# Will this change to a Trainium2 kernel pass its check?

The kernel runs 3 model parts in a row (eva02, sana, gemma270) on the 8 cores of one Trainium2 chip. It is written with Tile and Bass and kept as a source tree under src/, which a build step joins into one file. The check builds it, runs it in the instruction-level simulator with the race detector on, and compares the outputs with a reference. The source before the change passes.

## The change

~~~diff
--- a/src/common/env.py
+++ b/src/common/env.py
@@ -17,7 +17,7 @@
         self.rows = RowBias(tc, arena, "rows", "rows", 0, 2496, [
             ("e_b_down", 0, 0, e("b_down")), ("s_b_mdown", 0, 1344, s("b_mdown")), ("e_b_up", 32, 0, e("b_up")), ("s_b_v", 32, 1344, s("b_v")),
             ("e_b_o", 64, 0, e("b_o")), ("s_b_o", 64, 1344, s("b_o")), ("e_b_gate", 96, 0, e("b_gate")), ("s_b_k", 96, 1344, s("b_k"))])
-        self.expanded = None
+        self.expanded = self.h2 = self.normed = None
         self.sems, self.norms = {}, {n: scratch(arena, n, 4160 + 256 * i) for i, n in enumerate(NORMS)}
     def sem(self, name):
         if name not in self.sems:
--- a/src/eva02/attention.py
+++ b/src/eva02/attention.py
@@ -12,28 +12,30 @@
     pr.finish((K, 1))
     pr.turn((Q, 0))
     env.stream.pump(s, 14, after=(s.pe, pr.last))
-    pr.matmuls((V, 0), range(6))
+    pr.matmuls((V, 0), range(2))
     pr.turn((K, 1))
-    pr.finish((V, 0), range(6, 8))
-    pr.matmuls((Q, 1), range(4))
-    for u in ((K, 0), (K, 1), (Q, 0)):
+    pr.matmuls((V, 0), range(2, 5))
+    for u in ((K, 0), (Q, 0)):
         s.pe.wait(*pr.turned[u])
     mx.unit(0, 0, 0, [pr.read[K, 1]])
-    mx.unit(0, 1, 1, [pr.read[V, 0], pr.read[Q, 0]])
+    pr.finish((V, 0), range(5, 8))
+    mx.unit(1, 0, 1, [pr.read[V, 0], pr.read[Q, 0]])
+    pr.matmuls((Q, 1), range(4))
+    mx.unit(2, 0, 0)
     pr.finish((Q, 1), range(4, 8))
-    mx.unit(1, 0, 0)
-    pr.matmuls((V, 1), range(4))
+    mx.unit(3, 0, 1)
+    pr.matmuls((V, 1), range(3))
     pr.turn((Q, 1), on_pool=True)
-    mx.unit(1, 1, 1)
-    pr.finish((V, 1), range(4, 8))
+    s.pe.wait(*pr.turned[K, 1])
+    mx.unit(0, 1, 0)
+    pr.finish((V, 1), range(3, 8))
     env.stream.give(s, pr.load, pr.last)
     cache.load_values(env, s, t, s.pe, pr.last)
-    mx.unit(2, 0, 0)
+    mx.unit(1, 1, 1)
     pr.values(0, 6, pr.free[6])
-    mx.unit(2, 1, 1)
+    mx.unit(2, 1, 0)
     pr.values(1, 4, [pr.read[V, 1], pr.read[Q, 1]])
     s.pe.wait(*pr.free[7][0])
-    mx.unit(3, 0, 0)
     warm(7, 3)
     mx.unit(3, 1, 1)
     warm(7, 8)
@@ -57,7 +59,7 @@
     warm(7, 2)
     mix.divide(0, 2, end, on_act=False)
     end = mix.chunk(1, 3, rows, between=lambda r: warm(7, 3) if r == 1 else None)
-    warm(0, 8)
+    warm(0, 12)
     for i in range(2):
         s.hold_all([mix.s_read[i][0], (s.pe, s.pe.n)], env.arena.pairs[i])
     mix.divide(1, 3, end, on_act=True)
--- a/src/eva02/gate.py
+++ b/src/eva02/gate.py
@@ -1,11 +1,14 @@
 from src.common.ops import FN, MULT
 ORDER = (((0, 0), 2), ((0, 1), 3), ((1, 0), 0), ((1, 1), 1), ((0, 2), 2), ((1, 2), 3))
-def run(env, s, t):
+def products(env, s, t, loads, first, last):
     nc, ar, c = env.nc, env.arena, env.consts
-    a = s.act.sig(nc.scalar.copy(t["x2"][:], ar.pairs[0][:, :]))
-    s.hold(s.act, a, t["x2"])
-    loads, silu, hid, read, last = {}, {}, {}, {0: [(s.act, a)]}, {}
-    for n, ((tile, j), pair) in enumerate(ORDER):
+    silu, hid, read = {}, {}, {}
+    if first == 0:
+        s.act.wait(*env.normed)
+        a = s.act.sig(nc.scalar.copy(t["x2"][:], ar.pairs[0][:, :]))
+        s.hold(s.act, a, t["x2"], ar.pairs[0])
+    for n in range(first, last):
+        (tile, j), pair = ORDER[n]
         src, banks, done = t[("h2T", "h2T_par")[tile]], (2 * pair, 2 * pair + 1), []
         if j not in loads:
             loads[j] = [env.stream.take(s) for _ in range(2)]
@@ -15,13 +18,15 @@
             env.rows.open(c.ones, ar.bank(banks[i])[:, 0:448], ("e_b_gate", "e_b_up")[i], slice(j * 448, j * 448 + 448))
         for i in range(2):
             for k in range(8):
+                if first == 0:
+                    s.pe.wait(*env.h2[k])
                 v = nc.tensor.matmul(ar.bank(banks[i])[:, 0:448], src[:, k, :], loads[j][i][1][:, k, :], start=False, stop=k == 7)
             done.append(s.pe.sig(v))
             if tile:
                 env.stream.give(s, loads[j][i][0], done[i])
         out = t["hid"][:, tile, j * 448:j * 448 + 448]
         s.act.wait(s.pe, done[0])
-        if n > 2:
+        if n - 3 in hid:
             s.act.wait(s.dve, hid[n - 3])
         silu[n] = s.act.sig(nc.scalar.activation(out=t["silu"][:, n % 3], in_=ar.bank(banks[0])[:, 0:448], func=FN.Silu))
         s.dve.wait(s.pe, done[1])
@@ -29,11 +34,12 @@
         hid[n] = s.dve.sig(nc.vector.tensor_tensor(out=out, in0=ar.bank(banks[1])[:, 0:448], in1=t["silu"][:, n % 3], op=MULT))
         s.dve.wait(s.dve, hid[n])
         stat = s.dve.sig(nc.vector.bn_stats(out=t["stat"][:, tile, 6 * j:6 * j + 6], in_=out))
-        read[pair] = last[pair] = [(s.act, silu[n]), (s.dve, hid[n])]
-    for pair, readers in last.items():
-        for r in readers:
-            s.hold(*r, ar.pairs[pair])
-    s.hold(s.dve, stat, t["stat"], t["hid"])
-    nc.scalar.preload_act_table_set("abs_reciprocal_sqrt_and_small")
-    s.uses(t["h2T"], t["h2T_par"], t["silu"], c.half, env.rows.tile)
+        read[pair] = [(s.act, silu[n]), (s.dve, hid[n])]
+    for pair, readers in read.items():
+        s.hold_all(readers, ar.pairs[pair])
+    s.hold(s.dve, stat, t["stat"], t["hid"], t["silu"])
+def rest(env, s, t, loads):
+    products(env, s, t, loads, 2, 6)
+    env.nc.scalar.preload_act_table_set("abs_reciprocal_sqrt_and_small")
+    s.uses(t["h2T"], t["h2T_par"], env.consts.half, env.rows.tile)
 
--- a/src/eva02/hidden.py
+++ b/src/eva02/hidden.py
@@ -31,7 +31,7 @@
 def down_partner(env, s, t):
     nc, ar = env.nc, env.arena
     m, ready = scalars(env, s, t)
-    spin(nc, s, ar, 6, env.consts.ident, t["h2T"][:].rearrange("p a b -> p (a b)")[:, 0:512], 14, [])
+    spin(nc, s, ar, 6, env.consts.ident, t["h2T"][:].rearrange("p a b -> p (a b)")[:, 0:512], 7, [])
     par = turned(env, s, t, 1, m[1], ready[1], [4, 5], [], (s.act, s.dve))
     par.pair(0)
     par.pair(1)
--- a/src/eva02/layer.py
+++ b/src/eva02/layer.py
@@ -11,11 +11,11 @@
     ex.swap("mix", t["own"][:], t["mix"][:])
     env.stream.settle()
     with section("e_out") as s:
-        mlp_in.run(env, s, t)
+        loads = mlp_in.run(env, s, t)
     ex.to_partner("h_mlp", t["h2T_par"][:], t["h2T"][:])
     env.stream.settle()
     with section("e_gate") as s:
-        gate.run(env, s, t)
+        gate.rest(env, s, t, loads)
     ex.to_partner("stats", t["stat_par"][:], t["stat"][:])
     env.stream.settle()
     with section("e_down") as s:
--- a/src/eva02/mlp_in.py
+++ b/src/eva02/mlp_in.py
@@ -1,6 +1,7 @@
 from src.common.norm import RowNorm
 from src.common.turn import Turner
 from src.common.warm import spin
+from src.eva02.gate import products
 def open_residual(env, s, t):
     nc, ar, c = env.nc, env.arena, env.consts
     env.rows.wait(s)
@@ -36,10 +37,13 @@
     got = Turner(nc, s, ar, env.consts.ident, tiles, [2, 3, 6, 7], lanes=(s.act, s.dve)).all()
     for i, x in enumerate(got[1::2]):
         s.hold(*x, t["h2T"], ar.pairs[(1, 1, 3, 3)[i]])
-    s.hold(*q[3], pair)
+    env.h2, env.normed = got, q[3]
     nc.scalar.preload_act_table_set("silu_and_others")
 def run(env, s, t):
     open_residual(env, s, t)
     second_norm(env, s, t, out_projection(env, s, t))
+    loads = {}
+    products(env, s, t, loads, 0, 2)
     s.uses(t["own"], t["x_own"], t["xh_m"], env.consts.half, env.vec_a.cols, env.rows.tile)
+    return loads
 
--- a/src/eva02/own_norm.py
+++ b/src/eva02/own_norm.py
@@ -1,6 +1,6 @@
 import concourse.bass as bass
 from src.common.norm import RowNorm
-from src.common.ops import ADD
+from src.common.ops import ADD, MULT
 from src.common.warm import spin
 def loads(env, s, t, g):
     nc, c = env.nc, env.consts
@@ -56,11 +56,9 @@
     turn(1)
     statistics(3)
     env.vec_n.transpose(s, c.ident, ready, 7)
-    gains(env, s, t, 0, 2)
     turn(2)
-    gains(env, s, t, 2, 4)
     turn(3)
-    gains(env, s, t, 4, 8)
+    gains(env, s, t)
     done = biases(env, s, t)
     table(env, s, t, 0)
     table(env, s, t, 1)
@@ -80,12 +78,12 @@
     s.dve.wait(s.pe, p)
     s.uses(t["bias16"], env.stream.slot(0))
     return s.dve.sig(nc.vector.tensor_tensor(out=t["bias"][:], in0=ar.bank(6)[:, 0:3], in1=v.cols[:, 16:19], op=ADD))
-def gains(env, s, t, k0, k1):
+def gains(env, s, t):
     nc, v, w = env.nc, env.vec_n, env.stream.peek(0)
-    s.act.wait_dma(*env.stream.landed(0))
-    s.act.wait(s.dve, v.ready)
-    for k in range(k0, k1):
-        s.act.sig(nc.scalar.mul(t["w_gain"][:, :, k, :], w[:, :, k, :], v.cols[:, k:k + 1]))
+    s.dve.wait_dma(*env.stream.landed(0))
+    s.dve.wait(s.dve, v.ready)
+    for k in range(8):
+        s.dve.sig(nc.vector.tensor_scalar(out=t["w_gain"][:, :, k, :], in0=w[:, :, k, :], scalar1=v.cols[:, k:k + 1], scalar2=None, op0=MULT))
 def expand(env, s, t):
     nc = env.nc
     s.pool.wait_dma(env.sem("angles"), 64)
--- a/src/sana/layer.py
+++ b/src/sana/layer.py
@@ -11,9 +11,16 @@
     mx = attend.mix(env, s, t, q, bd)
     norm = mlp.out_projection(env, s, t, mx)
     free = cache.turn_keys(env, s, t, 3, [0, 1, 2])
-    mlp.second_norm(env, s, t, norm, free)
+    h2 = mlp.second_norm(env, s, t, norm, free)
+    mlp.keep_residual(env, s, t)
+    env.nc.scalar.preload_act_table_set("gelu_apprx_tanh_and_others")
+    up = []
+    own = mlp.up(env, s, t, 0, t["h2T_s"], up, (0, 1, 2), free + [h2[5]], False, h2)
+    s.hold(*own[7], env.arena.pairs[0])
+    s.hold(*own[11], env.arena.pairs[1], t["hidT_s"])
     s.uses(*(t[n] for n in ("xh_s", "hT_s", "every", "qT", "bd", "mix_s", "mixT", "rden", "y")))
     s.uses(env.consts.half, env.vec_b.cols, env.rows.tile)
+    return up
 def enter_section(env, t, ex, loads):
     with env.lanes.section("s_enter") as s:
         enter.run(env, s, t, hidden.down_own(env, s, t, loads))
@@ -21,27 +28,25 @@
     env.stream.settle()
 def attention_section(env, t, ex):
     with env.lanes.section("s_attention") as s:
-        attention(env, s, t)
+        up = attention(env, s, t)
     ex.to_partner("h2_s", t["h2T_s_par"][:], t["h2T_s"][:])
     env.stream.settle()
-def mlp_sections(env, t, ex):
+    return up
+def mlp_sections(env, t, ex, up):
     section, nc = env.lanes.section, env.nc
     with section("s_up") as s:
-        nc.scalar.preload_act_table_set("gelu_apprx_tanh_and_others")
-        up, down, x3 = [], [], mlp.keep_residual(env, s, t)
-        own = mlp.up(env, s, t, 0, t["h2T_s"], up, (0, 1, 2), [], False)
-        par = mlp.up(env, s, t, 1, t["h2T_s_par"], up, (3, 4, 5), [x3[2]], True)
-        done = mlp.down(env, s, t, 1, down, (6, 7, 0), par, False, [own[3]])
+        down = []
+        par = mlp.up(env, s, t, 1, t["h2T_s_par"], up, (4, 5, 6), [], True)
+        done = mlp.down(env, s, t, 1, down, (7, 0, 1), par, False, [])
         for n in range(3):
             cols, lane = slice(n * 384, n * 384 + 384), (s.dve, s.act, s.dve)[n]
             lane.wait(s.pe, done[n])
-            src = env.arena.bank((6, 7, 0)[n])[:, 0:384]
+            src = env.arena.bank((7, 0, 1)[n])[:, 0:384]
             v = lane.sig(nc.scalar.copy(t["part_s"][:, cols], src) if lane is s.act else nc.vector.tensor_copy(t["part_s"][:, cols], src))
             s.hold(lane, v, t["part_s"], env.arena.pairs[3], env.arena.pairs[0])
         nc.scalar.preload_act_table_set("abs_reciprocal_sqrt_and_small")
-        s.hold(*own[11], env.arena.pairs[1], env.arena.pairs[0])
-        s.hold(*par[11], env.arena.pairs[1], env.arena.pairs[2], t["hidT_s"])
-        s.uses(t["h2T_s"], t["h2T_s_par"], env.vec_b.cols)
+        s.hold(*par[11], env.arena.pairs[2], env.arena.pairs[3], t["hidT_s"])
+        s.uses(t["h2T_s_par"], env.vec_b.cols)
     ex.to_partner("part_s", t["part_s_in"][:], t["part_s"][:])
     env.stream.settle()
     with section("s_down") as s:
--- a/src/sana/mlp.py
+++ b/src/sana/mlp.py
@@ -21,21 +21,23 @@
     nc, ar, xh, v = env.nc, env.arena, t["xh_s"], env.vec_b
     q = [norm.apply(xh[:, n * 384:n * 384 + 384], ar.bank(5 + n)[:, 0:384]) for n in range(3)]
     tiles = [(xh[:, k * 128:k * 128 + 128], q[k // 3], v("s_g_m", k), v("s_b_m", k), t["h2T_s"][:, k, :]) for k in range(9)]
-    got = Turner(nc, s, ar, env.consts.ident, tiles, [3, 4, 0, 1, 2], free, lanes=(s.act, s.dve)).all()
-    s.hold(*q[2], ar.pairs[2], ar.pairs[3])
-    for i, bank in enumerate((3, 4, 0, 1, 2)):
-        s.hold(*got[min(2 * i + 1, 8)], ar.pairs[bank // 2], t["h2T_s"])
+    got = Turner(nc, s, ar, env.consts.ident, tiles, [3, 4, 2, 3, 4], free, lanes=(s.act, s.dve)).all()
+    s.hold_all(got[-3:], t["h2T_s"], ar.pairs[1], ar.pairs[2])
+    s.act.wait(*q[2])
+    return got
 def keep_residual(env, s, t):
     out = []
     for n in range(3):
         out.append((s.act, s.act.sig(env.nc.scalar.copy(t["x3"][:, n * 384:n * 384 + 384], env.arena.bank(5 + n)[:, 0:384]))))
-    s.hold(*out[2], t["x3"])
+    s.hold(*out[2], t["x3"], env.arena.pairs[2], env.arena.pairs[3])
     return out
-def up(env, s, t, tile, src, loads, banks, free, give):
+def up(env, s, t, tile, src, loads, banks, free, give, ready=()):
     nc, ar, v, got, width = env.nc, env.arena, env.vec_b, [], lambda m: 128 if m < 11 else 32
     for w in free:
         s.pe.wait(*w)
     for k in range(9):
+        for x in ready[k:k + 1]:
+            s.pe.wait(*x)
         if k % 2 == 0 and len(loads) < 5:
             loads.append(env.stream.take(s))
         w = loads[k // 2][1][:, k % 2]
--- a/src/schedule.py
+++ b/src/schedule.py
@@ -33,9 +33,9 @@
         ex = exchange.Exchange(env.tc, cc)
         sana_layer.enter_section(env, t, ex, eva02_layer.run(env, t, ex))
         y0.send(ex)
-        sana_layer.attention_section(env, t, ex)
+        up = sana_layer.attention_section(env, t, ex)
         y0.store(ex)
-        sana_layer.mlp_sections(env, t, ex)
+        sana_layer.mlp_sections(env, t, ex, up)
         y1.send(ex)
         y1.store(ex)
         gemma_layer.attention_section(env, t, ex)
~~~

## Review

No result has been printed yet; the diff moves work across sections in the eva02 and sana layers and reorders attention matmuls. Which files make up src/, so that the placement of tiles and the lane and hold helpers can be opened?

~~~text
$ wc -l src/*
    1 src/NAME
  206 src/build.py
   26 src/common/arena.py
   30 src/common/consts.py
   25 src/common/env.py
   39 src/common/exchange.py
   48 src/common/lanes.py
   28 src/common/norm.py
    6 src/common/ops.py
   13 src/common/outputs.py
   16 src/common/rowbias.py
   73 src/common/stream.py
   31 src/common/turn.py
   34 src/common/vectors.py
    7 src/common/warm.py
   65 src/eva02/attention.py
   38 src/eva02/gate.py
   84 src/eva02/hidden.py
   26 src/eva02/layer.py
   13 src/eva02/loads.py
   77 src/eva02/mixing.py
   44 src/eva02/mlp_in.py
  102 src/eva02/own_norm.py
   39 src/eva02/plan.py
   59 src/eva02/project.py
   41 src/eva02/scores.py
   62 src/gemma270/attend.py
   27 src/gemma270/cache.py
   29 src/gemma270/hand.py
   28 src/gemma270/layer.py
   28 src/gemma270/leave.py
   12 src/gemma270/loads.py
   68 src/gemma270/mlp.py
   26 src/gemma270/plan.py
   49 src/gemma270/project.py
   16 src/gemma270/rms.py
   17 src/main.py
   76 src/sana/attend.py
   79 src/sana/enter.py
   62 src/sana/layer.py
   12 src/sana/loads.py
   73 src/sana/mlp.py
   21 src/sana/plan.py
   42 src/schedule.py
 1898 total
~~~

The listing gave the files, among them src/common/lanes.py and plan.py in each layer folder. How do hold, hold_all, uses, wait and section in src/common/lanes.py work?

~~~text
$ cat -n src/common/lanes.py | sed -n '1,48p'
1	from contextlib import contextmanager
2	class Lane:
3	    def __init__(self, eng, sem):
4	        self.eng, self.sem, self.n, self.seen = eng, sem, 0, {}
5	    def sig(self, inst):
6	        inst.then_inc(self.sem, 1)
7	        self.n += 1
8	        return self.n
9	    def wait(self, other, n):
10	        if n > self.seen.get(id(other), 0):
11	            self.seen[id(other)] = n
12	            self.eng.wait_ge(other.sem, n)
13	    def wait_dma(self, sem, n):
14	        self.eng.wait_ge(sem, n)
15	class Section:
16	    def __init__(self, nc, sems):
17	        self.pe, self.act, self.dve, self.pool = (
18	            Lane(e, s) for e, s in zip((nc.tensor, nc.scalar, nc.vector, nc.gpsimd), sems)
19	        )
20	        self.done, self.all, self.late, self.norm_read = {}, [], [], {}
21	    def hold(self, lane, n, *tensors):
22	        self.done.setdefault((lane.sem, n), []).extend(t[:] for t in tensors)
23	    def hold_all(self, waits, *tensors):
24	        for w in waits:
25	            self.hold(*w, *tensors)
26	    def uses(self, *tensors):
27	        self.all.extend(tensors)
28	    def close(self):
29	        for tensor, given in self.late:
30	            if not given():
31	                self.hold(self.pe, self.pe.n, tensor)
32	        lanes = [x for x in (self.pe, self.act, self.dve, self.pool) if x.n]
33	        for x in lanes:
34	            self.hold(x, x.n, *self.all)
35	        return self.done
36	class Lanes:
37	    def __init__(self, tc):
38	        self.tc = tc
39	        self.sets = [[tc.alloc_semaphore(f"{e}{i}") for e in ("pe", "act", "dve", "pool")] for i in range(2)]
40	        self.turn = 0
41	    @contextmanager
42	    def section(self, name):
43	        s = Section(self.tc.nc, self.sets[self.turn])
44	        self.turn ^= 1
45	        done = {}
46	        with self.tc.tile_critical(name=name, done=done):
47	            yield s
48	            done.update(s.close())
~~~

The listing gave plan.py in src/eva02 with 39 lines. Where are w_gain, silu, hid, x2, h2T, stat and the attention tiles placed there, and which tiles share bytes?

~~~text
$ cat -n src/eva02/plan.py | sed -n '1,39p'
1	from src.common.ops import BF16, F32
2	PLAN = {
3	    "trig": ([128, 2, 1024], BF16, "work", 0),
4	    "expand": ([128, 2, 1024], BF16, "work", 4096),
5	    "angles": ([128, 2, 8, 32], BF16, "work", 8192),
6	    "raw": ([128, 3, 1024], BF16, "work", 9216),
7	    "x4": ([128, 4, 1024], BF16, "work", 15360),
8	    "xh": ([128, 2, 1024], BF16, "work", 9216),
9	    "w_gain": ([128, 3, 8, 128], BF16, "work", 23552),
10	    "turn_a": ([128, 2, 512], F32, "work", 15360),
11	    "turn_b": ([128, 2, 512], F32, "work", 19456),
12	    "probs": ([128, 6, 2, 512], BF16, "work", 23552),
13	    "recip": ([128, 512], F32, "work", 35840),
14	    "x_own": ([128, 1024], BF16, "work", 39936),
15	    "xh_m": ([128, 1024], BF16, "work", 37888),
16	    "bias": ([128, 3], F32, "work", 44032),
17	    "bias16": ([128, 8], BF16, "work", 44064),
18	    "x2": ([128, 1024], F32, "work", 0),
19	    "h2T": ([128, 8, 128], BF16, "work", 4096),
20	    "silu": ([128, 3, 448], BF16, "work", 6144),
21	    "hid": ([128, 2, 1344], BF16, "work", 8832),
22	    "hidT": ([128, 2, 11, 128], BF16, "work", 14208),
23	    "y": ([128, 1152], BF16, "work", 19840),
24	    "part_out": ([128, 1024], BF16, "work", 37888),
25	    "stat": ([128, 2, 18], F32, "work", 24192),
26	    "stat_all": ([128, 2, 2, 18], F32, "work", 24352),
27	    "own": ([128, 8, 128], BF16, "land", 0),
28	    "h2T_par": ([128, 8, 128], BF16, "land", 2048),
29	    "part_in": ([128, 1024], BF16, "land", 4096),
30	    "stat_par": ([128, 2, 18], F32, "land", 6144),
31	    "val": ([128, 8, 128], BF16, "cache", 18432),
32	    "qk": ([128, 2, 1024], BF16, "cache", 20480),
33	    "m_row": ([128, 1024], BF16, "cache", 24576),
34	    "mix": ([128, 8, 128], BF16, "cache", 26624),
35	    "max_part": ([128, 8, 2, 2], F32, "cache", 28672),
36	    "max_neg": ([128, 2, 8], BF16, "cache", 28800),
37	    "max_t": ([128, 4, 2], F32, "cache", 28864),
38	}
39	PLAN |= {f"{h}{i}": ([128, 8, 128], BF16, "cache", 8192 * n + 2048 * i) for n, h in enumerate("ab") for i in range(4)}
~~~

Lanes alternates two semaphore sets per section; in region work plan.py places x2 over bytes of trig, silu over expand and angles, hid over angles, raw and xh, and stat over w_gain and probs. The attention part of the change moves mx.unit calls around the projections. What does src/eva02/attention.py hold and wait on in its 65 lines, beyond the lines in the diff?

~~~text
$ cat -n src/eva02/attention.py | sed -n '1,65p'
1	from src.common.warm import spin
2	from src.eva02.mixing import Mixing
3	from src.eva02.project import K, Q, V, Projections
4	from src.eva02.scores import Maxima
5	from src.gemma270 import cache
6	def run(env, s, t):
7	    pr, mx, mix = Projections(env, s, t), Maxima(env, s, t), Mixing(env, s, t)
8	    warm = lambda bank, n: spin(env.nc, s, env.arena, bank, env.consts.ident, t["raw"][:, K, 0:512], n, [])
9	    pr.finish((K, 0))
10	    pr.finish((Q, 0))
11	    pr.turn((K, 0))
12	    pr.finish((K, 1))
13	    pr.turn((Q, 0))
14	    env.stream.pump(s, 14, after=(s.pe, pr.last))
15	    pr.matmuls((V, 0), range(6))
16	    pr.turn((K, 1))
17	    pr.finish((V, 0), range(6, 8))
18	    pr.matmuls((Q, 1), range(4))
19	    for u in ((K, 0), (K, 1), (Q, 0)):
20	        s.pe.wait(*pr.turned[u])
21	    mx.unit(0, 0, 0, [pr.read[K, 1]])
22	    mx.unit(0, 1, 1, [pr.read[V, 0], pr.read[Q, 0]])
23	    pr.finish((Q, 1), range(4, 8))
24	    mx.unit(1, 0, 0)
25	    pr.matmuls((V, 1), range(4))
26	    pr.turn((Q, 1), on_pool=True)
27	    mx.unit(1, 1, 1)
28	    pr.finish((V, 1), range(4, 8))
29	    env.stream.give(s, pr.load, pr.last)
30	    cache.load_values(env, s, t, s.pe, pr.last)
31	    mx.unit(2, 0, 0)
32	    pr.values(0, 6, pr.free[6])
33	    mx.unit(2, 1, 1)
34	    pr.values(1, 4, [pr.read[V, 1], pr.read[Q, 1]])
35	    s.pe.wait(*pr.free[7][0])
36	    mx.unit(3, 0, 0)
37	    warm(7, 3)
38	    mx.unit(3, 1, 1)
39	    warm(7, 8)
40	    mx.read[3] = [pr.read["val", 0]]
41	    s.pe.wait(*pr.turned[Q, 1])
42	    mx.prepare(0)
43	    rows = mx.rows(0, 6)
44	    mix.open(0, mx.read[0] + mx.read[1])
45	    warm(7, 2)
46	    s.pe.wait(*pr.read["val", 1])
47	    def between(r):
48	        if r == 1:
49	            warm(4, 2)
50	        mx.unit(4 + r // 2, r % 2, 3)
51	    end = mix.chunk(0, 2, rows, between)
52	    mx.prepare(1)
53	    s.pe.wait(*mix.s_read[0][0])
54	    warm(0, 2)
55	    rows = mx.rows(1, 6)
56	    mix.open(1, [])
57	    warm(7, 2)
58	    mix.divide(0, 2, end, on_act=False)
59	    end = mix.chunk(1, 3, rows, between=lambda r: warm(7, 3) if r == 1 else None)
60	    warm(0, 8)
61	    for i in range(2):
62	        s.hold_all([mix.s_read[i][0], (s.pe, s.pe.n)], env.arena.pairs[i])
63	    mix.divide(1, 3, end, on_act=True)
64	    names = ("a0", "a1", "a2", "a3", "b0", "b1", "b2", "b3", "w_gain", "bias", "raw", "trig", "turn_a", "turn_b", "qk", "val", "probs", "m_row", "max_part", "max_neg", "max_t", "recip", "mix")
65	    s.uses(*(t[n] for n in names), env.consts.half)
~~~

The diff reorders pr.matmuls, pr.finish and pr.turn. Which banks, waits and reads do these set in src/eva02/project.py?

~~~text
$ cat -n src/eva02/project.py | sed -n '1,59p'
1	from src.common.ops import ADD, FN, MULT
2	Q, K, V = 0, 1, 2
3	BANK = {(K, 0): 0, (K, 1): 1, (Q, 0): 2, (V, 0): 3, (Q, 1): 4, (V, 1): 5}
4	TURN = {(K, 0): 6, (K, 1): 7, (Q, 0): 6, (Q, 1): 7}
5	class Projections:
6	    def __init__(self, env, s, t):
7	        self.env, self.s, self.t = env, s, t
8	        self.nc, self.ar, self.c = env.nc, env.arena, env.consts
9	        self.raw, self.turned, self.free, self.read = {}, {}, {}, {}
10	        self.load, _ = env.stream.take(s)
11	        self.w = t["w_gain"]
12	    def matmuls(self, u, ks):
13	        i, ch = u
14	        for k in ks:
15	            for j in range(4):
16	                out = self.ar.bank(BANK[u])[:, j * 128:j * 128 + 128]
17	                v = self.nc.tensor.matmul(out, self.w[:, i, k, :], self.t[f"{'ab'[ch]}{j}"][:, k, :], start=k == 0 and j == 0, stop=k == 7 and j == 3)
18	        return v
19	    def finish(self, u, ks=range(8)):
20	        nc, s, (i, ch) = self.nc, self.s, u
21	        n = s.pe.sig(self.matmuls(u, ks))
22	        s.act.wait(s.pe, n)
23	        out = self.t["raw"][:, i, ch * 512:ch * 512 + 512]
24	        self.raw[u] = s.act.sig(nc.scalar.activation(out=out, in_=self.ar.bank(BANK[u]), func=FN.Identity, bias=self.t["bias"][:, i:i + 1], scale=1.0))
25	        self.read[u] = (s.act, self.raw[u])
26	        self.last = n
27	    def turn(self, u, on_pool=False):
28	        nc, s, t, (i, ch) = self.nc, self.s, self.t, u
29	        c5 = slice(ch * 512, ch * 512 + 512)
30	        bank, raw, b = self.ar.bank(TURN[u]), t["raw"][:, i, c5], len(self.turned) % 2
31	        s.pe.wait(s.act, self.raw[u])
32	        for w in self.free.get(TURN[u], []):
33	            s.pe.wait(*w)
34	        p = s.pe.sig(nc.tensor.matmul(bank, self.c.rot, raw, start=True, stop=True))
35	        s.pool.wait(s.act, self.raw[u])
36	        for w in self.free.get(("turn", b), []):
37	            s.pool.wait(*w)
38	            s.dve.wait(*w)
39	        a = s.pool.sig(nc.gpsimd.tensor_tensor(out=t["turn_a"][:, b], in0=raw, in1=t["trig"][:, 0, c5], op=MULT))
40	        s.dve.wait(s.pe, p)
41	        m = s.dve.sig(nc.vector.tensor_tensor(out=t["turn_b"][:, b], in0=bank, in1=t["trig"][:, 1, c5], op=MULT))
42	        self.free[TURN[u]] = [(s.dve, m)]
43	        lane, eng = (s.pool, nc.gpsimd) if on_pool else (s.dve, nc.vector)
44	        lane.wait(s.pool, a)
45	        lane.wait(s.dve, m)
46	        self.turned[u] = (lane, lane.sig(eng.tensor_tensor(out=t["qk"][:, i, c5], in0=t["turn_a"][:, b], in1=t["turn_b"][:, b], op=ADD)))
47	        self.free["turn", b] = [self.turned[u]]
48	    def values(self, ch, bank, free):
49	        nc, s, t = self.nc, self.s, self.t
50	        s.pe.wait(s.act, self.raw[V, ch])
51	        for w in free:
52	            s.pe.wait(*w)
53	        for j in range(4):
54	            col = ch * 512 + j * 128
55	            v = nc.tensor.transpose(self.ar.bank16(bank)[:, j * 128:j * 128 + 128], t["raw"][:, V, col:col + 128], self.c.ident)
56	        p = s.pe.sig(v)
57	        s.act.wait(s.pe, p)
58	        out = t["val"][:, ch * 4:ch * 4 + 4].rearrange("p a b -> p (a b)")
59	        self.read["val", ch] = (s.act, s.act.sig(nc.scalar.copy(out, self.ar.bank16(bank)[:, 0:512])))
~~~

The diff changes the arguments of mx.unit. Which banks and waits does unit use in src/eva02/scores.py?

~~~text
$ cat -n src/eva02/scores.py | sed -n '1,41p'
1	from src.common.ops import MAX, MULT, X
2	ROWS = [slice(0, 64), slice(64, 128)]
3	class Maxima:
4	    def __init__(self, env, s, t):
5	        self.s, self.t, self.nc, self.ar, self.c = s, t, env.nc, env.arena, env.consts
6	        self.read = {}
7	    def unit(self, i, half, pair, free=()):
8	        nc, s, qk, banks = self.nc, self.s, self.t["qk"], self.ar.pairs[pair]
9	        for w in list(free) + self.read.get(pair, []):
10	            s.pe.wait(*w)
11	        for h in range(2):
12	            r = ROWS[h]
13	            v = nc.tensor.matmul(banks[:, h * 512:h * 512 + 512], qk[r, 0, i * 128:i * 128 + 128], qk[r, 1, half * 512:half * 512 + 512], start=True, stop=True)
14	        p = s.pe.sig(v)
15	        s.dve.wait(s.pe, p)
16	        n = s.dve.sig(nc.vector.tensor_reduce(out=self.t["max_part"][:, i, half], in_=banks[:].rearrange("p (h c) -> p h c", h=2), axis=X, op=MAX))
17	        self.read[pair] = [(s.dve, n)]
18	    def prepare(self, ch):
19	        nc, s, t = self.nc, self.s, self.t
20	        i4 = slice(ch * 4, ch * 4 + 4)
21	        s.dve.wait(s.dve, s.dve.n)
22	        n = s.dve.sig(nc.vector.tensor_tensor(out=t["max_t"][:], in0=t["max_part"][:, i4, 0], in1=t["max_part"][:, i4, 1], op=MAX))
23	        s.dve.wait(s.dve, n)
24	        self.ready = s.dve.sig(nc.vector.tensor_scalar(out=t["max_neg"][:, :, i4].rearrange("p h i -> p i h"), in0=t["max_t"][:], scalar1=-1.0, scalar2=None, op0=MULT))
25	    def rows(self, ch, bank):
26	        nc, s, t = self.nc, self.s, self.t
27	        for w in self.read[bank // 2]:
28	            s.pe.wait(*w)
29	        s.pe.wait(s.dve, self.ready)
30	        ps = self.ar.bank(bank)
31	        for h in range(2):
32	            for j in range(4):
33	                v = nc.tensor.matmul(ps[h * 64:h * 64 + 1, j * 128:j * 128 + 128], t["max_neg"][:, h, ch * 4 + j:ch * 4 + j + 1], self.c.ident, start=True, stop=True)
34	        p = s.pe.sig(v)
35	        c5 = slice(ch * 512, ch * 512 + 512)
36	        s.dve.wait(s.pe, p)
37	        s.act.wait(s.pe, p)
38	        n = s.dve.sig(nc.vector.tensor_copy(t["m_row"][0:1, c5], ps[0:1, :]))
39	        a = s.act.sig(nc.scalar.copy(t["m_row"][64:65, c5], ps[64:65, :]))
40	        self.read[bank // 2] = [(s.dve, n), (s.act, a)]
41	        return self.read[bank // 2]
~~~

The lines of attention.py, project.py and scores.py give each mx.unit its bank and turned waits; K half 0 and Q wait before unit(0, 0, 0), K half 1 before unit(0, 1, 0). What in src/eva02/own_norm.py orders the w_gain writes, now on DVE, with their readers?

~~~text
$ cat -n src/eva02/own_norm.py | sed -n '1,80p'
1	import concourse.bass as bass
2	from src.common.norm import RowNorm
3	from src.common.ops import ADD
4	from src.common.warm import spin
5	def loads(env, s, t, g):
6	    nc, c = env.nc, env.consts
7	    x = lambda q, i: q.dma_start(out=t["x4"][:, i], in_=g("x")[i * 128:i * 128 + 128, :]).then_inc(env.sem(f"x{i}"), 16)
8	    nc.scalar.preload_act_table_set("abs_reciprocal_sqrt_and_small")
9	    x(nc.sync, 0)
10	    c.load(nc.scalar)
11	    x(nc.scalar, 1)
12	    env.vec_n.load(s, nc.scalar, False)
13	    env.stream.pump(s, 1)
14	    x(nc.scalar, 2)
15	    odd = nc.gpsimd.partition_id() % 2
16	    for half in range(2):
17	        first = odd * 512 if half == 0 else 512 - odd * 512
18	        for i, n in enumerate(("cos", "sin")):
19	            src = g(n)[bass.ds(first, 512), :].rearrange("(t p) c -> p t c", p=128)
20	            nc.gpsimd.dma_start(out=t["angles"][:, i, half * 4:half * 4 + 4], in_=src).then_inc(env.sem("angles"), 16)
21	    x(nc.sync, 3)
22	    pid = nc.sync.partition_id()
23	    nc.sync.dma_start(out=t["x_own"][:], in_=g("x")[bass.ds(pid // 2 * 128, 128), :]).then_inc(env.sem("x_own"), 16)
24	    env.vec_a.load(s, nc.sync, True)
25	    env.rows.load(nc.sync)
26	    env.vec_b.load(s, nc.sync, True)
27	def run(env, s, t, g):
28	    nc, ar, c = env.nc, env.arena, env.consts
29	    loads(env, s, t, g)
30	    c.start(s)
31	    norms, xh_read = {}, {}
32	    def statistics(i):
33	        norms[i] = RowNorm(env, s, ("e_a", "e_a2")[i % 2], 1e-6)
34	        s.dve.wait_dma(env.sem(f"x{i}"), 16)
35	        for h in range(2):
36	            norms[i].chunk(t["x4"][:, i, h * 512:h * 512 + 512])
37	        norms[i].finish()
38	    def turn(i):
39	        xh = t["xh"][:, i % 2]
40	        if i > 1:
41	            s.dve.wait(s.pe, xh_read[i - 2])
42	        s.pe.wait(*norms[i].apply(xh, t["x4"][:, i]))
43	        for k in range(8):
44	            v = nc.tensor.transpose(ar.bank16(i)[:, k * 128:k * 128 + 128], xh[:, k * 128:k * 128 + 128], c.ident)
45	        xh_read[i] = s.pe.sig(v)
46	        s.act.wait(s.pe, xh_read[i])
47	        a = s.act.sig(nc.scalar.copy(t[f"a{i}"][:].rearrange("p k c -> p (k c)"), ar.bank16(i)))
48	        s.hold(s.act, a, t[f"a{i}"], ar.pairs[i // 2])
49	    expand(env, s, t)
50	    statistics(0)
51	    statistics(1)
52	    ready = c.cast(s)
53	    s.pe.wait(s.dve, ready)
54	    turn(0)
55	    statistics(2)
56	    turn(1)
57	    statistics(3)
58	    env.vec_n.transpose(s, c.ident, ready, 7)
59	    gains(env, s, t, 0, 2)
60	    turn(2)
61	    gains(env, s, t, 2, 4)
62	    turn(3)
63	    gains(env, s, t, 4, 8)
64	    done = biases(env, s, t)
65	    table(env, s, t, 0)
66	    table(env, s, t, 1)
67	    nc.scalar.preload_act_table_set("natural_log_exp_and_others")
68	    spin(nc, s, ar, 6, c.ident, t["expand"][:, 0, 0:512], 3, [(s.dve, done)])
69	    s.uses(t["x4"], t["xh"], t["x_own"], t["w_gain"], t["bias"], env.rows.tile, t["angles"], t["expand"], t["trig"], ar.pairs[3], ar.pairs[2])
70	def biases(env, s, t):
71	    nc, ar, v, w = env.nc, env.arena, env.vec_n, env.stream.peek(0)
72	    s.dve.wait(s.dve, v.ready)
73	    b16 = s.dve.sig(nc.vector.tensor_copy(t["bias16"][:], v.cols[:, 8:16]))
74	    s.pe.wait_dma(*env.stream.landed(0))
75	    s.pe.wait(s.dve, b16)
76	    for i in range(3):
77	        for k in range(8):
78	            x = nc.tensor.matmul(ar.bank(6)[:, i:i + 1], w[:, i, k, :], t["bias16"][:, k:k + 1], start=k == 0, stop=k == 7)
79	    p = s.pe.sig(x)
80	    s.dve.wait(s.pe, p)
~~~

The sana attention section now also runs the own half of up, into hidT_s. In src/sana/plan.py, which tiles share bytes with hidT_s, x3 and h2T_s?

~~~text
$ cat -n src/sana/plan.py | sed -n '1,21p'
1	from src.common.ops import BF16, F32
2	PLAN = {
3	    "xh_s": ([128, 1152], BF16, "work", 0),
4	    "state": ([128, 297], BF16, "work", 2304),
5	    "rden": ([128, 3, 12], F32, "work", 2912),
6	    "hT_s": ([128, 9, 128], BF16, "work", 4096),
7	    "kk": ([128, 1152], BF16, "work", 6400),
8	    "vv": ([128, 36, 33], BF16, "work", 8704),
9	    "mix_s": ([128, 1152], BF16, "work", 11104),
10	    "mixT": ([128, 9, 128], BF16, "work", 13408),
11	    "bd": ([128, 9, 132], BF16, "work", 15712),
12	    "qT": ([128, 9, 128], BF16, "work", 22144),
13	    "x3": ([128, 1152], F32, "work", 26752),
14	    "hidT_s": ([128, 2, 12, 128], BF16, "work", 31360),
15	    "h2T_s": ([128, 9, 128], BF16, "work", 37888),
16	    "part_s": ([128, 1152], BF16, "work", 11104),
17	    "y1": ([128, 1152], BF16, "work", 22144),
18	    "every": ([128, 8, 297], BF16, "land", 6336),
19	    "h2T_s_par": ([128, 9, 128], BF16, "land", 11104),
20	    "part_s_in": ([128, 1152], BF16, "land", 13408),
21	}
~~~

second_norm's Turner now takes its banks in the order [3, 4, 2, 3, 4]. How does Turner in src/common/turn.py pick banks, wait on their earlier readers, and return got?

~~~text
$ cat -n src/common/turn.py | sed -n '1,31p'
1	from src.common.ops import ADD, FN, MULT
2	class Turner:
3	    def __init__(self, nc, s, arena, ident, tiles, banks, free=(), lanes=None):
4	        self.nc, self.s, self.arena, self.ident, self.tiles, self.banks = nc, s, arena, ident, tiles, banks
5	        self.got, self.readers, self.free, self.lanes = [], {}, free, lanes or (s.dve, s.act)
6	    def pair(self, i):
7	        nc, s, bank = self.nc, self.s, self.banks[i % len(self.banks)]
8	        for w in self.readers.get(bank, self.free):
9	            s.pe.wait(*w)
10	        part = self.tiles[2 * i:2 * i + 2]
11	        for j, (src, ready, *_) in enumerate(part):
12	            s.pe.wait(*ready)
13	            p = src.shape[-1]
14	            v = nc.tensor.transpose(self.arena.bank16(bank)[0:p, j * 128:j * 128 + 128], src, self.ident)
15	        n = s.pe.sig(v)
16	        lane = self.lanes[i % len(self.lanes)]
17	        lane.wait(s.pe, n)
18	        for j, (src, ready, g, b, dst) in enumerate(part):
19	            ps = self.arena.bank16(bank)[0:src.shape[-1], j * 128:j * 128 + 128]
20	            if lane is s.act:
21	                v = nc.scalar.activation(out=dst, in_=ps, func=FN.Identity, scale=g, bias=b) if g is not None else nc.scalar.copy(dst, ps)
22	            elif g is not None:
23	                v = nc.vector.tensor_scalar(out=dst, in0=ps, scalar1=g, scalar2=b, op0=MULT, op1=ADD)
24	            else:
25	                v = nc.vector.tensor_copy(dst, ps)
26	            self.got.append((lane, lane.sig(v)))
27	        self.readers[bank] = [self.got[-1]]
28	    def all(self):
29	        for i in range(-(-len(self.tiles) // 2)):
30	            self.pair(i)
31	        return self.got
~~~

Turner waits per bank. What does turn_keys from src/gemma270/cache.py wait on, and what does it return as free?

~~~text
$ cat -n src/gemma270/cache.py | sed -n '1,27p'
1	from src.gemma270.loads import KEY_TILES
2	def load_values(env, s, t, lane, n):
3	    nc = env.nc
4	    nc.sync.wait_ge(lane.sem, n)
5	    for b in range(2):
6	        nc.sync.dma_start(out=t["V"][:, b], in_=env.ins["gemma270_v_past"][b, 0].rearrange("(p t) e -> p t e", p=128)).then_inc(env.sem("values"), 16)
7	    s.uses(t["V"])
8	def turn_keys(env, s, t, i, banks, free=(), lanes=None):
9	    nc, ar = env.nc, env.arena
10	    b, t0, t1 = KEY_TILES[i]
11	    load, w = env.stream.take(s)
12	    lanes, read, n = lanes or (s.act,), {}, 0
13	    for j in range(2):
14	        for a in range(t0, t1, 4):
15	            z, bank, lane = min(a + 4, t1), banks[n % len(banks)], lanes[n % len(lanes)]
16	            for x in read.get(bank, free):
17	                s.pe.wait(*x)
18	            for k in range(a, z):
19	                v = nc.tensor.transpose(ar.bank16(bank)[:, (k - a) * 128:(k - a) * 128 + 128], w[:, k - t0, j * 128:j * 128 + 128], env.consts.ident)
20	            p = s.pe.sig(v)
21	            lane.wait(s.pe, p)
22	            dst, src = t["KT"][:, b, j, a * 128:z * 128], ar.bank16(bank)[:, 0:(z - a) * 128]
23	            read[bank] = [(lane, lane.sig(nc.scalar.copy(dst, src) if lane is s.act else nc.vector.tensor_copy(dst, src)))]
24	            n += 1
25	    env.stream.give(s, load, p)
26	    s.uses(t["KT"])
27	    return [x for r in read.values() for x in r]
~~~

Pair 2 is now written in e_out, and products adds no pair wait before the first of these writes. Which banks does src/eva02/mixing.py use in e_attention, and which holds does divide place on pairs 2 and 3?

~~~text
$ cat -n src/eva02/mixing.py | sed -n '1,77p'
1	import concourse.bass as bass
2	from src.common.ops import FN, MULT
3	ROWS = [slice(0, 64), slice(64, 128)]
4	PROBS = 6
5	class Mixing:
6	    def __init__(self, env, s, t):
7	        self.s, self.t, self.nc, self.ar, self.c = s, t, env.nc, env.arena, env.consts
8	        self.odd = env.nc.vector.partition_id() % 2
9	        self.n, self.s_read, self.p_read, self.rec_read = 0, [[], []], [None] * PROBS, []
10	    def open(self, ch, waits):
11	        for w in waits:
12	            self.s.pe.wait(*w)
13	        self.ahead = [self._dots(ch, r) for r in range(2)]
14	    def chunk(self, ch, out_pair, waits, between=None):
15	        for w in waits:
16	            self.s.pe.wait(*w)
17	        exps = []
18	        for r in range(9):
19	            if r < 8:
20	                exps.append(self._scores(ch, r))
21	                if between:
22	                    between(r)
23	            if r > 0:
24	                self._products(r - 1, out_pair, exps[r - 1])
25	        return self.s.pe.n
26	    def _dots(self, ch, r):
27	        k, c5 = self.n % 2, slice(ch * 512, ch * 512 + 512)
28	        self.n += 1
29	        for w in self.s_read[k]:
30	            self.s.pe.wait(*w)
31	        for h in range(2):
32	            qk = self.t["qk"]
33	            self.nc.tensor.matmul(self.ar.pairs[k][:, h * 512:h * 512 + 512], qk[ROWS[h], 1, r * 128:r * 128 + 128], qk[ROWS[h], 0, c5], start=True, stop=False)
34	        return k, (self.n - 1) % PROBS
35	    def _scores(self, ch, r):
36	        nc, s, t = self.nc, self.s, self.t
37	        k, slot = self.ahead[r] if r < 2 else self._dots(ch, r)
38	        c5 = slice(ch * 512, ch * 512 + 512)
39	        for h in range(2):
40	            one = slice(h * 64, h * 64 + 1)
41	            v = nc.tensor.matmul(self.ar.pairs[k][:, h * 512:h * 512 + 512], self.c.ones[one, :], t["m_row"][one, c5], start=False, stop=True)
42	        p = s.pe.sig(v)
43	        if self.p_read[slot]:
44	            s.act.wait(*self.p_read[slot])
45	        s.act.wait(s.pe, p)
46	        a = s.act.sig(nc.scalar.activation(out=t["probs"][:, slot].rearrange("p h c -> p (h c)"), in_=self.ar.pairs[k][:, :], func=FN.Exp, scale=0.125))
47	        self.s_read[k] = [(s.act, a)]
48	        return slot, a
49	    def _products(self, r, out_pair, exp):
50	        nc, s, t = self.nc, self.s, self.t
51	        slot, a = exp
52	        s.pe.wait(s.act, a)
53	        for b in range(2):
54	            for h in range(2):
55	                lhs = self.c.ones[:, 0:64] if b else t["val"][:, r, h * 64:h * 64 + 64]
56	                v = nc.tensor.matmul(self.ar.pairs[out_pair][ROWS[h], b * 512:b * 512 + 512], lhs, t["probs"][:, slot, h, :], start=r == 0, stop=r == 7)
57	        self.p_read[slot] = (s.pe, s.pe.sig(v))
58	    def divide(self, ch, out_pair, ready, on_act):
59	        nc, s, t, rec = self.nc, self.s, self.t, self.t["recip"]
60	        o = self.ar.pairs[out_pair]
61	        if on_act:
62	            for w in self.rec_read:
63	                s.act.wait(*w)
64	            s.act.wait(s.pe, ready)
65	            a = s.act.sig(nc.scalar.activation(out=rec[:], in_=o[:, 512:1024], func=FN.Ln))
66	            s.act.wait(s.act, a)
67	            a = s.act.sig(nc.scalar.activation(out=rec[:], in_=rec[:], func=FN.Exp, scale=-1.0))
68	            s.dve.wait(s.act, a)
69	        else:
70	            s.dve.wait(s.pe, ready)
71	            a = s.dve.sig(nc.vector.reciprocal(out=rec[:], in_=o[:, 512:1024]))
72	            s.dve.wait(s.dve, a)
73	        odd = self.odd if ch == 0 else 1 - self.odd
74	        out = t["mix"][:].rearrange("p (s two) c -> p two s c", two=2)[:, bass.ds(odd, 1)]
75	        n = s.dve.sig(nc.vector.tensor_tensor(out=out, in0=o[:, 0:512].rearrange("p (o s c) -> p o s c", o=1, s=4), in1=rec[:].rearrange("p (o s c) -> p o s c", o=1, s=4), op=MULT))
76	        self.rec_read = [(s.dve, n)]
77	        s.hold(s.dve, n, o)
~~~

mixing.py holds pair 2 by the DVE divide; the open matter is x3 and hidT_s, now written in s_attention. Between attention_section and mlp_sections, y0.store runs after x3 and hidT_s are now written. On which lane does norm.apply run, on which lane does spin signal, and where do outputs send and store, in src/common?

~~~text
$ grep -rnE 'spin|def apply|def chunk|s\.act|s\.dve|self\.rows|ex\.|sig\(|return|matmul\(' src/common
src/common/rowbias.py:16:        return self.nc.tensor.matmul(out, ones[p:p + 1, :], self.tile[p:p + 1, at + cols.start:at + cols.stop], start=True, stop=stop)
src/common/turn.py:5:        self.got, self.readers, self.free, self.lanes = [], {}, free, lanes or (s.dve, s.act)
src/common/turn.py:15:        n = s.pe.sig(v)
src/common/turn.py:20:            if lane is s.act:
src/common/turn.py:26:            self.got.append((lane, lane.sig(v)))
src/common/turn.py:31:        return self.got
src/common/norm.py:4:    return {"st": p("st", 36, 0), "mv": p("mv", 2, 160), "rs": p("rs", 1, 192)}
src/common/norm.py:10:    def chunk(self, src, *ready):
src/common/norm.py:13:            self.s.dve.wait(*w)
src/common/norm.py:15:            self.s.dve.wait(*self.s.norm_read[self.site])
src/common/norm.py:16:        self.last = self.s.dve.sig(self.nc.vector.bn_stats(out=self.m["st"][:, 6 * i:6 * i + 6], in_=src))
src/common/norm.py:17:        return self.last
src/common/norm.py:20:        s.dve.wait(s.dve, self.last)
src/common/norm.py:21:        a = s.dve.sig(nc.vector.bn_aggr(out=m["mv"][:], in_=m["st"][:, 0:6 * self.n]))
src/common/norm.py:22:        s.act.wait(s.dve, a)
src/common/norm.py:23:        self.ready = s.act.sig(nc.scalar.activation(out=m["rs"][:], in_=m["mv"][:, 1:2], func=FN.Abs_reciprocal_sqrt, bias=self.eps, scale=1.0))
src/common/norm.py:24:    def apply(self, out, src):
src/common/norm.py:26:        s.dve.wait(s.act, self.ready)
src/common/norm.py:27:        s.norm_read[self.site] = (s.act, self.ready)
src/common/norm.py:28:        return s.dve, s.dve.sig(self.nc.vector.tensor_scalar(out=out, in0=src, scalar1=m["mv"][:, 0:1], scalar2=m["rs"][:, 0:1], op0=SUB, op1=MULT))
src/common/warm.py:1:def spin(nc, s, arena, bank, lhsT, rhs, n, ready):
src/common/warm.py:6:        v = nc.tensor.matmul(arena.bank(bank)[:, 0:width], lhsT, rhs, start=True, stop=True)
src/common/warm.py:7:    return s.pe.sig(v)
src/common/outputs.py:5:        self.rows = env.nc.dram_tensor(name + "_rows", [1024, width], BF16)
src/common/outputs.py:8:        ex.to_first(self.name, lambda rank: self.rows[slot(rank) * 128:slot(rank) * 128 + 128, :], self.tile[:, 0:self.width])
src/common/outputs.py:11:        for _ in ex.on_first(self.name, self.rows[:, :]):
src/common/outputs.py:13:            nc.gpsimd.dma_start(out=self.out[128:1024, :], in_=self.rows[128:1024, :])
src/common/arena.py:20:        return self.nc.alloc_sbuf_tensor_at(name, shape, dtype, offset=self.base + start + at)
src/common/arena.py:22:        return {n: self.place(n, *p) for n, p in plan.items()}
src/common/arena.py:24:        return self.pairs[i // 2][:, i % 2 * 512:i % 2 * 512 + 512]
src/common/arena.py:26:        return self.bank(i).bitcast(BF16)
src/common/stream.py:21:        return self.slots[n % SLOTS]
src/common/stream.py:29:            return flat
src/common/stream.py:31:        return flat.rearrange(f"p ({names}) -> p {names}", **dict(zip("abc", shape)))
src/common/stream.py:39:                    return
src/common/stream.py:51:        return self.view(n)
src/common/stream.py:53:        return self.filled[n % SLOTS], self.target[n]
src/common/stream.py:59:        return n, self.view(n)
src/common/stream.py:73:    return out
src/common/lanes.py:5:    def sig(self, inst):
(61 lines in all)
~~~

The grep showed norm.apply on DVE, spin signalling on PE and output rows 128 to 1023 being stored from DRAM rows.

## Verdict

1. The change moves the w_gain scaling to DVE, reorders the attention units, and starts gate products in e_out and the own up products in s_attention.
2. w_gain: gains waits for slot 0 and v.ready; own_norm.py line 69 lists w_gain on each lane with a count, so e_attention waits for DVE.
3. Attention: unit(0, 0, 0) needs K half 0 and Q half 0; K half 1 is awaited before unit(0, 1, 0). Banks 0 to 3 wait for K1, V0 and Q0 readers; unit lines 9 and 10 wait for the earlier reduce.
4. e_out: pair 2 waits for divide (mixing.py line 77). The first product waits for all h2, freeing banks 6 and 7. x2, silu, hid and stat alias trig, raw, probs and others held by uses. silu slots 0 and 1 carry a DVE hold into e_gate.
5. s_attention: free and h2[5] guard banks 0 to 2; Turner guards reused banks 3 and 4. x3 copies wait for q[2] and hold pairs 2 and 3; own[7] and own[11] hold pairs 0 and 1.
6. The largest risk is x3 and hidT_s (work 26752 to 37504) written before y0.store. It does not fire: y ends at 22144, below both tiles.

Forecast: passes.

## The check

~~~text
tile_stack_eva02_sana_gemma270.py: 42 modules, 1752 lines
Relative error of output 0 in the simulator: 4.780e-03
Relative error of output 1 in the simulator: 4.270e-03
Relative error of output 2 in the simulator: 5.753e-03
1 passed
~~~

## What the pass rests on

The check answered yes: the changed kernel passes, with errors near 5e-03. The first two gate products now share e_out with the Turner that writes h2T. Which waits stand in src/eva02/gate.py between the PE start of those products and their h2T reads?

~~~text
$ cat -n src/eva02/gate.py | sed -n '1,45p'
1	from src.common.ops import FN, MULT
2	ORDER = (((0, 0), 2), ((0, 1), 3), ((1, 0), 0), ((1, 1), 1), ((0, 2), 2), ((1, 2), 3))
3	def products(env, s, t, loads, first, last):
4	    nc, ar, c = env.nc, env.arena, env.consts
5	    silu, hid, read = {}, {}, {}
6	    if first == 0:
7	        s.act.wait(*env.normed)
8	        a = s.act.sig(nc.scalar.copy(t["x2"][:], ar.pairs[0][:, :]))
9	        s.hold(s.act, a, t["x2"], ar.pairs[0])
10	    for n in range(first, last):
11	        (tile, j), pair = ORDER[n]
12	        src, banks, done = t[("h2T", "h2T_par")[tile]], (2 * pair, 2 * pair + 1), []
13	        if j not in loads:
14	            loads[j] = [env.stream.take(s) for _ in range(2)]
15	        for w in read.get(pair, []):
16	            s.pe.wait(*w)
17	        for i in range(2):
18	            env.rows.open(c.ones, ar.bank(banks[i])[:, 0:448], ("e_b_gate", "e_b_up")[i], slice(j * 448, j * 448 + 448))
19	        for i in range(2):
20	            for k in range(8):
21	                if first == 0:
22	                    s.pe.wait(*env.h2[k])
23	                v = nc.tensor.matmul(ar.bank(banks[i])[:, 0:448], src[:, k, :], loads[j][i][1][:, k, :], start=False, stop=k == 7)
24	            done.append(s.pe.sig(v))
25	            if tile:
26	                env.stream.give(s, loads[j][i][0], done[i])
27	        out = t["hid"][:, tile, j * 448:j * 448 + 448]
28	        s.act.wait(s.pe, done[0])
29	        if n - 3 in hid:
30	            s.act.wait(s.dve, hid[n - 3])
31	        silu[n] = s.act.sig(nc.scalar.activation(out=t["silu"][:, n % 3], in_=ar.bank(banks[0])[:, 0:448], func=FN.Silu))
32	        s.dve.wait(s.pe, done[1])
33	        s.dve.wait(s.act, silu[n])
34	        hid[n] = s.dve.sig(nc.vector.tensor_tensor(out=out, in0=ar.bank(banks[1])[:, 0:448], in1=t["silu"][:, n % 3], op=MULT))
35	        s.dve.wait(s.dve, hid[n])
36	        stat = s.dve.sig(nc.vector.bn_stats(out=t["stat"][:, tile, 6 * j:6 * j + 6], in_=out))
37	        read[pair] = [(s.act, silu[n]), (s.dve, hid[n])]
38	    for pair, readers in read.items():
39	        s.hold_all(readers, ar.pairs[pair])
40	    s.hold(s.dve, stat, t["stat"], t["hid"], t["silu"])
41	def rest(env, s, t, loads):
42	    products(env, s, t, loads, 2, 6)
43	    env.nc.scalar.preload_act_table_set("abs_reciprocal_sqrt_and_small")
44	    s.uses(t["h2T"], t["h2T_par"], env.consts.half, env.rows.tile)
~~~

Lines 21 and 22 of gate.py hold the PE wait on env.h2[k]; lines 15 and 16 add a pair wait, which is empty for the first two products. Without line 22, does the check report unordered h2T accesses, and under which name?

Line 22 of src/eva02/gate.py makes PE wait for the ACT or DVE copy that fills h2T[:, k, :]. Before the change the products stood in e_gate, where the section edge gave this wait; within e_out Tile adds none. This Turner, given no free waits, waits on a reader just when a bank repeats, and its four pairs use four banks, so without line 22 PE likely has no wait on those copies. The first product should then read h2T unordered with the ACT copy of k = 0, likely after the bytes have landed.

~~~diff
--- a/src/eva02/gate.py
+++ b/src/eva02/gate.py
@@ -19,7 +19,7 @@
         for i in range(2):
             for k in range(8):
                 if first == 0:
-                    s.pe.wait(*env.h2[k])
+                    pass
                 v = nc.tensor.matmul(ar.bank(banks[i])[:, 0:448], src[:, k, :], loads[j][i][1][:, k, :], start=False, stop=k == 7)
             done.append(s.pe.sig(v))
             if tile:
~~~

The build should succeed, and the run should fail as a data race: RaceCondition on h2T between the PE matmul at gate.py line 23 and the ACT write of the Turner in e_out, likely on several or all workers.

~~~text
tile_stack_eva02_sana_gemma270.py: 42 modules, 1752 lines
E   concourse.bass_interp.WorkerRaceCondition: Worker process crashed during simulation: 1 (exit code 1), 3 (exit code 1), 4 (exit code 1), 6 (exit code 1)
E   Worker 1 raised bass_rust.RaceCondition: Single-core race (core 0)
E   READ(timed_kernel/h2T_155) without proper synchronization with prior op WRITE(timed_kernel/h2T_155) which is Activation instruction #46, but this READ is only synchronized with Activation instructions through #45.
E   Prior Instruction I-3266 : ACT Activation wait:S[DMAHOSTGEN0_88]>=32 out=[dt.bfloat16@timed_kernel/h2T_155_set:[[1024, 128], [1, 128]]] in=[dt.bfloat16@pair1_set:[[2048, 128], [1, 128]], dt.float32@timed_kernel/vec_a_cols_114_set+8:[[128, 128], [1, 1]], dt.float32@timed_kernel/vec_a_cols_114_set:[[128, 128], [1, 1]], 0] func=ActivationFunctionType.Identity  update:S[act0]++1 layer=timed_kernel
E   Current Instruction I-3293 :  PE Matmult out=[dt.float32@pair2_set:[[1024, 128], [1, 448]]] in=[dt.bfloat16@timed_kernel/slot4_98_set:[[3584, 128], [1, 448]], dt.bfloat16@timed_kernel/h2T_155_set:[[1024, 128], [1, 128]]] start_tensor_calc=False stop_tensor_calc=False tile_size=(128, 128) tile_position=(0, 0)  layer=timed_kernel
E   Prior WRITE AP: PhysicalAccessPattern(ap=[[1024, 128], [1, 128]], offset=0, dtype=dt.bfloat16, dynamic_ap_info=None, memref='timed_kernel/h2T_155', memsetref='timed_kernel/h2T_155_set', shape_register=None, bass_ap=None)
E   Current READ AP: PhysicalAccessPattern(ap=[[1024, 128], [1, 128]], offset=0, dtype=dt.bfloat16, dynamic_ap_info=None, memref='timed_kernel/h2T_155', memsetref='timed_kernel/h2T_155_set', shape_register=None, bass_ap=None)
E   Shadow view of prior WRITE:194
E   Shadow view of current READ:194
E   Prior Instruction Traceback:
E     File "test_sim_stack_eva02_sana_gemma270.py", line 1161, in test_tile_stack_eva02_sana_gemma270
E       _rtest()
E     File "test_sim_stack_eva02_sana_gemma270.py", line 867, in test_tile_stack_eva02_sana_gemma270
E       _ret = tile_stack_eva02_sana_gemma270_kernel(tc, ins, outs)
E     File "src/main.py:17, in tile_stack_eva02_sana_gemma270_kernel
E       schedule__run(common_env__Env(tc, common_arena__Arena(tc.nc, ctx), ins), outs)
E     File "src/schedule.py:34, in schedule__run
E       sana_layer__enter_section(env, t, ex, eva02_layer__run(env, t, ex))
E     File "src/eva02/layer.py:14, in eva02_layer__run
E       loads = eva02_mlp_in__run(env, s, t)
E     File "src/eva02/mlp_in.py:44, in eva02_mlp_in__run
E       eva02_mlp_in__second_norm(env, s, t, eva02_mlp_in__out_projection(env, s, t))
E     File "src/eva02/mlp_in.py:37, in eva02_mlp_in__second_norm
E       got = common_turn__Turner(nc, s, ar, env.consts.ident, tiles, [2, 3, 6, 7], lanes=(s.act, s.dve)).all()
E     File "src/common/turn.py:30, in all
E       self.pair(i)
E     File "src/common/turn.py:21, in pair
E       v = nc.scalar.activation(out=dst, in_=ps, func=common_ops__FN.Identity, scale=g, bias=b) if g is not None else nc.scalar.copy(dst, ps)
E   Current Instruction Traceback:
E     File "test_sim_stack_eva02_sana_gemma270.py", line 1161, in test_tile_stack_eva02_sana_gemma270
E       _rtest()
E     File "test_sim_stack_eva02_sana_gemma270.py", line 867, in test_tile_stack_eva02_sana_gemma270
E       _ret = tile_stack_eva02_sana_gemma270_kernel(tc, ins, outs)
E     File "src/main.py:17, in tile_stack_eva02_sana_gemma270_kernel
E       schedule__run(common_env__Env(tc, common_arena__Arena(tc.nc, ctx), ins), outs)
E     File "src/schedule.py:34, in schedule__run
E       sana_layer__enter_section(env, t, ex, eva02_layer__run(env, t, ex))
E     File "src/eva02/layer.py:14, in eva02_layer__run
E       loads = eva02_mlp_in__run(env, s, t)
E     File "src/eva02/mlp_in.py:46, in eva02_mlp_in__run
...
E     File "src/eva02/gate.py:23, in eva02_gate__products
E       v = nc.tensor.matmul(ar.bank(banks[i])[:, 0:448], src[:, k, :], loads[j][i][1][:, k, :], start=False, stop=k == 7)
E   caused by RuntimeError: in instruction I-3293: OpDebugInfo(OpDebugInfoData { op_name: None, tensorizer_id: None, filename: Some("tile_stack_eva02_sana_gemma270.py"), lineno: Some(672), bass_funcname: Some("eva02_gate__products"), kernel_name: Some("test_tile_stack_eva02_sana_gemma270:timed_kernel"), 
E   (The other workers' errors are in this exception's `raised`, and on stderr.)
1 failed
~~~

## Why

In the changed kernel the first two gate products run inside e_out, the section where the Turner's ACT and DVE copies fill h2T. For these two, line 22 of src/eva02/gate.py makes PE wait on env.h2[k] before it reads h2T[:, k, :]. With that wait the check passed. With it replaced by pass, worker 1 raised RaceCondition: the PE matmul at line 23 read h2T at offset 0, synchronized with ACT through #45, while the Turner's write was ACT #46. The runs do not isolate the other parts of the change, such as the own up products in s_attention or the w_gain scaling on DVE. In this kernel, PE products reading h2T held with a section edge after the copies, held inside e_out with the wait on env.h2, and raced there without it.

Read before the verdict: src/common/lanes.py:1-48, src/eva02/plan.py:1-39, src/eva02/attention.py:1-65, src/eva02/project.py:1-59, src/eva02/scores.py:1-41, src/eva02/own_norm.py:1-80, src/sana/plan.py:1-21, src/common/turn.py:1-31, src/gemma270/cache.py:1-27, src/eva02/mixing.py:1-77.
